# Will this change to a Trainium2 kernel pass its check?

The kernel runs 3 model parts in a row (qformer, siglip, santa) on the 8 cores of one Trainium2 chip. It is written with Tile and Bass and kept as a source tree under src/, which a build step joins into one file. The check builds it, runs it in the instruction-level simulator with the race detector on, and compares the outputs with a reference. The source before the change passes.

## The change

~~~diff
--- a/src/common/norm.py
+++ b/src/common/norm.py
@@ -46,12 +46,12 @@
         fill.pop(0)(s)
     pe.wait(a)
     a = pe.did(chain(nc, var, [(ones[:], sq[:, j, :]) for j in [*range(own), *range(twice)]]))
-    if fill:
-        fill.pop(0)(s)
     act.wait(a)
     a = act.did(nc.scalar.activation(rstd, var, ACT.Ln, scale=1.0 / (128 * n), bias=k.consts.eps(eps)))
     act.wait(a)
     a = act.did(nc.scalar.activation(rstd, rstd, ACT.Exp, scale=-0.5))
+    if fill:
+        fill.pop(0)(s)
     dve.wait(a, g)
     return out, dve.did(nc.vector.tensor_tensor(out, out, over(rstd, n), ALU.mult))
 
--- a/src/common/setup.py
+++ b/src/common/setup.py
@@ -17,6 +17,7 @@
         nc.vector.wait_ge(k.eye_sem, 16)
         s.dve.did(nc.vector.tensor_copy(c.ident[:], c.id32[:]))
         c.fill(k, s)
+        k.warm.fill(k, s)
         heads.zeros(k, s, p)
         s.pool.settle()
         s.pool.did(nc.gpsimd.memset(k.stack3.raw[:], 0.0))
--- /dev/null
+++ b/src/common/warm.py
@@ -0,0 +1,11 @@
+BANK = 7
+class Warm:
+    def __init__(self, put, dtype):
+        self.source = put("warm", [128, 512], dtype)
+    def fill(self, k, s):
+        s.pool.settle()
+        return s.pool.did(k.nc.gpsimd.memset(self.source[:], 1.0))
+def warm(k, n):
+    for _ in range(n):
+        k.nc.tensor.matmul(k.arena.bank(BANK), lhsT=k.consts.ones[:], rhs=k.warm.source[:], start=True, stop=True)
+
--- a/src/qformer/layer.py
+++ b/src/qformer/layer.py
@@ -3,32 +3,38 @@
 from src.common.lines import Section
 from src.common.matmul import blocks_of, fold
 from src.common.out_proj import project
+from src.common.warm import warm
 from src.qformer import cross_attention, heads, inputs, memory, residual, self_attention
 from src.qformer.plan import CROSS, MEMORY, SELF
 ALU = mybir.AluOpType
 BLOCKS = (128, 128, 128)
 def self_half(k, p):
     with Section(k, "q_self") as s:
+        warm(k, 8)
         marks = inputs.turn_x(k, s, p)
-        a = k.stack.turn(k, s, 7)
+        a = k.stack.turn(k, s, 6)
         for line in (s.act, s.dve, s.pool):
             line.wait(a)
         b = heads.mask_bias(k, s, p, "q_b_q", 0)
         s.act.wait(b)
         marks = self_attention.project(k, s, p, marks)
-        own = lambda s: inputs.turn_own(k, s, p, 7, a)
-        fill = [lambda s: memory.turn(k, s, p, own(s))]
+        fill = [lambda s: memory.turn(k, s, p, inputs.turn_own(k, s, p, 6, a))]
         self_attention.run(k, s, p, marks, fill)
     k.x.scatter("mix0", p.mix_got[0][:], p.mix_give[:])
-def out_half(k, p, n, w, names, before=None, fill=()):
-    with Section(k, f"q_out{n}") as s:
-        if before:
-            before(s)
-        ps, a = project(k, s, w, lambda c: p.mix_got[n][:, c, :], 8, 6, 0)
-        residual.close(k, s, p, ps, a, names, fill)
-    k.x.gather(f"x{n}", p.x_all[n][:], p.x_give[:].rearrange("p j t -> p (j t)"))
+def first_out(k, p):
+    with Section(k, "q_out0") as s:
+        keys = lambda b, *tiles: memory.keys(k, s, p, b, tiles)
+        keys(0, 0, 1)
+        ps, a = project(k, s, p.w_o, lambda c: p.mix_got[0][:, c, :], 8, 6, 0)
+        marks = []
+        def rest(s):
+            memory.keys_out(k, s, p, 0, marks[-1])
+            memory.keys_out(k, s, p, 1, keys(1, 0, 1, 2, 3))
+        fill = [lambda s: keys(0, 2), lambda s: marks.append(keys(0, 3)), rest]
+        residual.close(k, s, p, ps, a, ("q_g_a", "q_b_a", None), fill)
+    k.x.gather("x0", p.x_all[0][:], p.x_give[:].rearrange("p j t -> p (j t)"))
+    k.x.scatter("k", p.kT[:], p.k_give[:])
 def values(k, p):
-    k.x.scatter("k", p.kT[:], p.k_give[:])
     with Section(k, "q_values") as s:
         a = k.stack2.turn(k, s, 5)
         s.dve.wait(a)
@@ -48,15 +54,17 @@
         marks = down(k, s, p.w_down, p.hid, marks, 6, BLOCKS, p.y_give, (3, 4, 5))
         s.hand(p.y_give, *marks)
         k.stack3.turn(k, s, 6)
+        warm(k, 12)
     k.x.scatter("y", p.y_got[:], p.y_give[:])
-def first_out(k, p):
-    fill = [lambda s: memory.keys(k, s, p, 1, (0, 1)), lambda s: memory.keys(k, s, p, 1, (2, 3))]
-    out_half(k, p, 0, p.w_o, ("q_g_a", "q_b_a", None), lambda s: memory.keys(k, s, p, 0, range(4)), fill)
-    values(k, p)
 def second_out(k, p):
-    out_half(k, p, 1, p.w_co, ("q_g_c", "q_b_c", "q_b_down"))
+    with Section(k, "q_out1") as s:
+        warm(k, 8)
+        ps, a = project(k, s, p.w_co, lambda c: p.mix_got[1][:, c, :], 8, 6, 0)
+        fill = [lambda s: warm(k, 2), lambda s: warm(k, 3), lambda s: warm(k, 14)]
+        residual.close(k, s, p, ps, a, ("q_g_c", "q_b_c", "q_b_down"), fill)
+    k.x.gather("x1", p.x_all[1][:], p.x_give[:].rearrange("p j t -> p (j t)"))
 def close(k, s, p):
     ps = k.arena.bank(0)[:, 0:192]
     a = s.pe.did(fold(k.nc, k.consts.ident, ps, p.y_got))
-    return residual.close(k, s, p, ps.rearrange("p (j t) -> p j t", t=32), a, ("q_g_m", "q_b_m", None), end=True)
+    return residual.close(k, s, p, ps.rearrange("p (j t) -> p j t", t=32), a, ("q_g_m", "q_b_m", None), [lambda s: warm(k, 2), lambda s: warm(k, 3), lambda s: warm(k, 4)], end=True)
 
--- a/src/qformer/memory.py
+++ b/src/qformer/memory.py
@@ -4,24 +4,24 @@
 def starts(c):
     return c // 2 * 192 + c % 2 * 64
 def turn(k, s, p, free):
-    for bank, (lo, hi) in zip(MEMORY, ((0, 8), (8, 11))):
-        if lo:
-            s.pe.wait(free)
-        ps, ins = turn_blocks(k, [p.mem_nat[:, 128 * j : 128 * j + 128] for j in range(lo, hi)], bank, 128)
+    for lo, hi in ((0, 8), (8, 11)):
+        s.pe.wait(free)
+        ps, ins = turn_blocks(k, [p.mem_nat[:, 128 * j : 128 * j + 128] for j in range(lo, hi)], MEMORY[0], 128)
         a = s.pe.did(ins)
         s.act.wait(a)
-        s.act.did(k.nc.scalar.copy(p.memT[:, lo:hi, :], ps))
+        free = s.act.did(k.nc.scalar.copy(p.memT[:, lo:hi, :], ps))
 def keys(k, s, p, b, tiles):
     nc, ps = k.nc, k.arena.bank(MEMORY[b])
     for t in tiles:
         at, here = starts(4 * b + t), ps[:, 128 * t : 128 * t + 128]
         chain(nc, here, [(p.w_ck[:, j, at : at + 128], p.memT[:, j, :]) for j in range(11)], stop=False)
         ins = nc.tensor.matmul(here, lhsT=p.rows[:, at : 128 + at], rhs=k.consts.ones[0:1, :], start=False, stop=True)
-    if 3 in tiles:
-        a = s.pe.did(ins)
-        s.act.wait(a)
-        a = s.act.did(nc.scalar.copy(p.k_give[:, 4 * b : 4 * b + 4, :], ps.rearrange("p (s r) -> p s r", r=128)))
-        s.hand(MEMORY[b], a)
+    return s.pe.did(ins)
+def keys_out(k, s, p, b, ready):
+    s.act.wait(ready)
+    ps = k.arena.bank(MEMORY[b])
+    a = s.act.did(k.nc.scalar.copy(p.k_give[:, 4 * b : 4 * b + 4, :], ps.rearrange("p (s r) -> p s r", r=128)))
+    s.hand(MEMORY[b], a)
 def values(k, s, p):
     nc = k.nc
     for b, bank in enumerate(MEMORY):
--- a/src/qformer/plan.py
+++ b/src/qformer/plan.py
@@ -1,8 +1,8 @@
 from src.common.arena import BF, F32
 from src.common.attend import Rings
 SELF = Rings(rows=(0, 1), shifted=(2, 3), sums=(5,), outputs=(4,))
-CROSS = Rings(rows=(0, 1), shifted=(2, 3), sums=(5, 7), outputs=(4, 6))
-MEMORY = (6, 7)
+CROSS = Rings(rows=(0, 1), shifted=(2, 3), sums=(5,), outputs=(4, 6))
+MEMORY = (6, 5)
 class Plan:
     def __init__(self, m):
         p = m.early.put
--- a/src/santa/layer.py
+++ b/src/santa/layer.py
@@ -3,7 +3,7 @@
 def turn_keys(k, p):
     with Section(k, "t_keys") as s:
         s.pool.did(k.nc.gpsimd.memset(p.q_got[:, 8:16, :], 0.0))
-        keys.turn(k, s, p, (4, 5, 6, 7))
+        keys.turn(k, s, p, (3, 4, 5, 6))
 def attention_half(k, p):
     dma = k.v_row_sem
     with Section(k, "t_new") as s:
@@ -18,7 +18,7 @@
 def out_half(k, p):
     nc, ones, ident = k.nc, k.consts.ones, k.consts.ident
     with Section(k, "t_out") as s:
-        ps = k.arena.bank(7)[0:96, 0:256]
+        ps = k.arena.bank(0)[0:96, 0:256]
         nc.tensor.matmul(ps, lhsT=ones[0:1, 0:96], rhs=p.rows[:, 128:384], start=True, stop=False)
         res = p.res_got[:].rearrange("p c (b i) -> p (c b) i", i=2)
         for i in range(2):
--- a/src/schedule.py
+++ b/src/schedule.py
@@ -7,6 +7,7 @@
 from src.common.rows_out import natural, store
 from src.common.setup import more_vectors, setup
 from src.common.stream import Stream
+from src.common.warm import Warm
 from src.common.vectors import Columns, Stack
 from src.qformer import layer as qformer
 from src.qformer import load as qformer_load
@@ -43,7 +44,7 @@
         self.stack, self.stack2, self.stack3 = Stack(put, "stack", 21), Stack(put, "stack2", 40), Stack(put, "stack3", 100)
         columns = Columns(self.stack, self.stack2, self.stack3)
         self.col, self.wide = columns.col, columns.wide
-        self.stream = Stream(self)
+        self.stream, self.warm = Stream(self), Warm(put, BF)
         self.y0_all = self.nc.dram_tensor("y0_all", [256, 768], BF)
         self.y1_all = self.nc.dram_tensor("y1_all", [256, 1152], BF)
 def between(k, p, s):
--- a/src/siglip/attention.py
+++ b/src/siglip/attention.py
@@ -9,7 +9,7 @@
 def project(k, s, p):
     nc, pe = k.nc, s.pe
     marks = []
-    for i, bank in enumerate((4, 5, 6, 7)):
+    for i, bank in enumerate((4, 5, 6, 3)):
         ps = k.arena.bank(bank)[0:108, 0:256]
         a = pe.did(chain(nc, ps, [(p.w_qkv[:, j, i, :], blocks_of(p.x_all[0], 32, j)) for j in range(9)]))
         bias = k.col(f"s_pack{i}", parts=108)
--- a/src/siglip/layer.py
+++ b/src/siglip/layer.py
@@ -3,6 +3,7 @@
 from src.common.lines import Section
 from src.common.matmul import blocks_of, fold
 from src.common.out_proj import project
+from src.common.warm import warm
 from src.siglip import attention as heads
 from src.siglip import residual
 from src.siglip.config import FF_BLOCKS
@@ -13,6 +14,7 @@
 def attention(k, p):
     with Section(k, "s_attention") as s:
         heads.run(k, s, p)
+        warm(k, 10)
     k.x.scatter("s_mix", p.mix_got[:], p.mix_give[:])
 def out(k, p):
     with Section(k, "s_out") as s:
@@ -27,6 +29,7 @@
         marks = up(k, s, p.w_up, lambda j: blocks_of(p.x_all[1], 32, j), 9, FF_BLOCKS, lambda m: bias(k, m), p.hid, (0, 1, 2))
         marks = down(k, s, p.w_down, p.hid, marks, 9, FF_BLOCKS, p.y_give, (3, 4, 5, 6))
         s.hand(p.y_give, *marks)
+        warm(k, 12)
     k.x.scatter("s_y", p.y_got[:], p.y_give[:])
 def close(k, s, p):
     ps = k.arena.bank(0)[:, 0:288]
--- a/src/siglip/plan.py
+++ b/src/siglip/plan.py
@@ -1,6 +1,6 @@
 from src.common.arena import BF, F32
 from src.common.attend import Rings
-ATTEND = Rings(rows=(0, 1), shifted=(2, 3), sums=(5,), outputs=(6, 7))
+ATTEND = Rings(rows=(0, 1), shifted=(2, 3), sums=(5,), outputs=(6, 4))
 class Plan:
     def __init__(self, m):
         p = m.siglip.put
--- a/src/siglip/residual.py
+++ b/src/siglip/residual.py
@@ -1,5 +1,6 @@
 from concourse import mybir
 from src.common.norm import layer_norm, total
+from src.common.warm import warm
 ALU = mybir.AluOpType
 def enter(k, s, p, y0T, ready):
     nc, wide = k.nc, k.wide
@@ -11,7 +12,7 @@
         s.dve.did(nc.vector.tensor_tensor(p.xb[:, lo:hi, :], y0T[:, 0 : hi - lo, :], wide("s_b_o", 32, lo, hi), ALU.add))
 def middle(k, s, p, ps, ready):
     nc, wide = k.nc, k.wide
-    out, a = layer_norm(k, s, total(k, ps, p.xb, p.r), [ready], 9, 0, 32, 1e-6, lambda lo, hi: wide("s_g_m", 32, lo, hi), 1)
+    out, a = layer_norm(k, s, total(k, ps, p.xb, p.r), [ready], 9, 0, 32, 1e-6, lambda lo, hi: wide("s_g_m", 32, lo, hi), 1, [lambda s: warm(k, 2), lambda s: warm(k, 3), lambda s: warm(k, 14)])
     s.dve.wait(a)
     a = s.dve.did(nc.vector.tensor_tensor(p.x_give[:], out, wide("s_b_m", 32), ALU.add))
     s.hand(p.x_give, a)
~~~

## Review

The diff moves PSUM banks, adds writes to bank 7 through warm, and moves the second bank of MEMORY from 7 to 5. Which lines of src use MEMORY, CROSS, bank or hand?

~~~text
$ grep -rnE 'MEMORY|CROSS|SELF\b|ATTEND|bank\(|\.hand\(|\.turn\(|layer_norm\(|Section\(|turn_own' src
src/schedule.py:50:    with Section(k, "q_end") as sec:
src/schedule.py:57:    with Section(k, "s_end") as sec:
src/common/turn.py:5:    ps = k.arena.bank(bank, BF)[:, 0 : n * rows].rearrange("p (j r) -> p j r", r=rows)
src/common/turn.py:12:    ps = k.arena.bank(bank, BF)[0:cols, 0 : 128 * n]
src/common/norm.py:16:def layer_norm(k, s, x, ready, own, twice, width, eps, gain, bank, fill=()):
src/common/norm.py:23:    mean, var = (k.arena.bank(b)[:, 0:width] for b in (bank, bank + 1))
src/common/arena.py:28:    def bank(self, i, dtype=F32):
src/common/rows_out.py:4:    with Section(k, name) as s:
src/common/setup.py:8:    with Section(k, "setup") as s:
src/common/setup.py:25:    with Section(k, name) as s:
src/common/vectors.py:16:        ps = k.arena.bank(bank, BF)[:, 0 : self.rows]
src/common/ffn.py:8:        ps = k.arena.bank(banks[m % len(banks)])[0:n, 0:256]
src/common/ffn.py:21:        ps = k.arena.bank(banks[i % len(banks)])[:, 0 : 256 * n]
src/common/out_proj.py:5:    ps = k.arena.bank(bank)[:, 0 : nb * 32].rearrange("p (j t) -> p j t", t=32)
src/common/attend.py:26:            ps = k.arena.bank(rings.rows[i % len(rings.rows)])[:, 0 : 128 * each]
src/common/attend.py:43:            ps = k.arena.bank(rings.shifted[i % len(rings.shifted)])[:, 0 : 128 * each]
src/common/attend.py:57:        total = k.arena.bank(rings.sums[u % len(rings.sums)])[:, 0:128]
src/common/attend.py:68:        o = k.arena.bank(rings.outputs[u % len(rings.outputs)])[0:parts, 0:128]
src/qformer/self_attention.py:6:from src.qformer.plan import SELF
src/qformer/self_attention.py:11:    kps, qps = a.bank(3)[:, 0:256], a.bank(4)[:, 0:256]
src/qformer/self_attention.py:12:    vps = a.bank(5)[:, 0:256].rearrange("p (t c) -> p t c", c=128)
src/qformer/self_attention.py:28:    a = attend(k, s, units, 2, (value, [values]), SCALE, SELF, k.attn.views(3, 2), heads.finish(k, s, p), fill)
src/qformer/self_attention.py:29:    s.hand(p.mix_give, a)
src/qformer/layer.py:7:from src.qformer.plan import CROSS, MEMORY, SELF
src/qformer/layer.py:11:    with Section(k, "q_self") as s:
src/qformer/layer.py:13:        a = k.stack.turn(k, s, 7)
src/qformer/layer.py:19:        own = lambda s: inputs.turn_own(k, s, p, 7, a)
src/qformer/layer.py:20:        fill = [lambda s: memory.turn(k, s, p, own(s))]
src/qformer/layer.py:24:    with Section(k, f"q_out{n}") as s:
src/qformer/layer.py:32:    with Section(k, "q_values") as s:
src/qformer/layer.py:33:        a = k.stack2.turn(k, s, 5)
src/qformer/layer.py:41:    with Section(k, "q_cross") as s:
src/qformer/layer.py:45:    with Section(k, "q_ffn") as s:
src/qformer/layer.py:49:        s.hand(p.y_give, *marks)
src/qformer/layer.py:50:        k.stack3.turn(k, s, 6)
src/qformer/layer.py:59:    ps = k.arena.bank(0)[:, 0:192]
src/qformer/inputs.py:15:def turn_own(k, s, p, bank, free):
src/qformer/plan.py:3:SELF = Rings(rows=(0, 1), shifted=(2, 3), sums=(5,), outputs=(4,))
src/qformer/plan.py:4:CROSS = Rings(rows=(0, 1), shifted=(2, 3), sums=(5, 7), outputs=(4, 6))
src/qformer/plan.py:5:MEMORY = (6, 7)
(88 lines in all)
~~~

The result listed the users of banks but stopped at 40 of 88 lines; bank numbers come, among other places, from plan.py and from call arguments in layer.py. In what order do the schedule's sections run, and where is Warm's source placed relative to other allocations in schedule.py, which the diff changes?

~~~text
$ cat -n src/schedule.py | sed -n '20,99p'
20	from src.siglip import residual as siglip_residual
21	from src.siglip.pack import pack
22	from src.siglip.plan import Plan as SiglipPlan
23	NAMES = ("k", "v", "mix0", "x0", "mix1", "x1", "y", "y0", "s_x0", "s_mix", "s_x1", "s_y", "y1", "t_res", "t_h", "t_q", "t_mix", "t_y")
24	class Memory:
25	    def __init__(self, a):
26	        self.kept = a.region("kept", 25 * 1024)
27	        self.early = a.region("early", 42752)
28	        self.outs = a.region("outs", 24576)
29	        self.siglip = a.region("siglip", 29120)
30	        self.santa = a.region("santa", 24576)
31	        self.work = a.region("work", 62 * 1024)
32	        self.last = self.work.again(36 * 1024)
33	class State:
34	    def __init__(self, tc, ins, outs):
35	        self.tc, self.nc, self.ins, self.outs = tc, tc.nc, ins, outs
36	        self.arena = Arena(self.nc)
37	        self.memory = m = Memory(self.arena)
38	        put = m.kept.put
39	        self.sems = {n: tc.alloc_semaphore("line_" + n) for n in ("pe", "act", "dve", "pool")}
40	        self.eye_sem, self.setup_sem, self.v_row_sem = (tc.alloc_semaphore(n) for n in ("eye", "setup", "v_row"))
41	        self.vector_sems = [tc.alloc_semaphore(f"vectors{i}") for i in range(2)]
42	        self.consts, self.norm, self.attn = Consts(self, put), Norm(put), Scratch(put)
43	        self.stack, self.stack2, self.stack3 = Stack(put, "stack", 21), Stack(put, "stack2", 40), Stack(put, "stack3", 100)
44	        columns = Columns(self.stack, self.stack2, self.stack3)
45	        self.col, self.wide = columns.col, columns.wide
46	        self.stream = Stream(self)
47	        self.y0_all = self.nc.dram_tensor("y0_all", [256, 768], BF)
48	        self.y1_all = self.nc.dram_tensor("y1_all", [256, 1152], BF)
49	def between(k, p, s):
50	    with Section(k, "q_end") as sec:
51	        a = qformer.close(k, sec, p)
52	        siglip_residual.enter(k, sec, s, p.y0T, a)
53	    k.x.gather("s_x0", s.x_all[0][:], siglip.flat(s.x_give))
54	    natural(k, "y0_rows", p.y0T, p.y0, 6, (3,))
55	    k.x.gather_rows("y0", k.y0_all[:, :], p.y0[:])
56	def last(k, s, t):
57	    with Section(k, "s_end") as sec:
58	        santa_residual.enter(k, sec, t, s.y1T, siglip.close(k, sec, s))
59	    k.x.gather("t_h", t.h_all[:], siglip.flat(t.h_give))
60	    k.x.scatter("t_res", t.res_got[:], t.res_give[:].rearrange("p (s f) -> p s f", s=8))
61	    natural(k, "y1_rows", s.y1T, s.y1, 9, (4, 5))
62	    k.x.gather_rows("y1", k.y1_all[:, :], s.y1[:])
63	def run(tc, ins, outs):
64	    k = State(tc, ins, outs)
65	    m, st = k.memory, k.stream
66	    p, s, t = QformerPlan(m), SiglipPlan(m), SantaPlan(m)
67	    with tc.manual_schedule():
68	        k.x = Exchanges(k, NAMES, [*p.shared(), *s.shared(), *t.shared(), k.y0_all, k.y1_all])
69	        qformer_load.tokens(k, p, st)
70	        setup(k, p)
71	        pid = k.nc.sync.partition_id()
72	        qformer_load.first(k, p, st, pid)
73	        qformer.self_half(k, p)
74	        more_vectors(k, "vectors2", k.nc.scalar, k.vector_sems[0], k.stack2, qformer_load.later_vectors(k, p, k.stack2))
75	        st.after(p.mix_got[0])
76	        qformer_load.cross(k, p, st, pid)
77	        qformer.first_out(k, p)
78	        st.after(p.x_all[0])
79	        qformer_load.late(k, p, st)
80	        siglip_load.vectors(k, k.stack3)
81	        more_vectors(k, "vectors3", k.nc.sync, k.vector_sems[1], k.stack3, santa_load.vectors(k, t, k.stack3))
82	        qformer.cross_half(k, p)
83	        st.after(p.mix_got[1])
84	        siglip_load.loads(k, s, st)
85	        qformer.second_out(k, p)
86	        st.after(p.x_all[1])
87	        siglip_load.ffn_weights(k, s, st, ("w_up",))
88	        qformer.ffn(k, p, lambda sec: pack(k, sec, s))
89	        st.after(p.y_got)
90	        siglip_load.out_weights(k, s, st)
91	        between(k, p, s)
92	        st.after(s.x_all[0])
93	        siglip_load.ffn_weights(k, s, st, ("w_down",))
94	        santa_load.cache(k, "k_past", t.k_nat, st)
95	        siglip.attention(k, s)
96	        st.after(s.mix_got)
97	        santa_load.cache(k, "v_past", t.v_nat, st)
98	        santa_load.loads(k, t, st, ("w_k",))
99	        siglip.out(k, s)
~~~

The result gave the order (q_self, loads, first_out, loads, cross_half, second_out, ffn, between, siglip) and a kept region of 25 * 1024; Warm's source would be put there after the stacks. The new first_out no longer calls values. Does layer.py call values elsewhere?

~~~text
$ cat -n src/qformer/layer.py | sed -n '1,65p'
1	from concourse import mybir
2	from src.common.ffn import down, up
3	from src.common.lines import Section
4	from src.common.matmul import blocks_of, fold
5	from src.common.out_proj import project
6	from src.qformer import cross_attention, heads, inputs, memory, residual, self_attention
7	from src.qformer.plan import CROSS, MEMORY, SELF
8	ALU = mybir.AluOpType
9	BLOCKS = (128, 128, 128)
10	def self_half(k, p):
11	    with Section(k, "q_self") as s:
12	        marks = inputs.turn_x(k, s, p)
13	        a = k.stack.turn(k, s, 7)
14	        for line in (s.act, s.dve, s.pool):
15	            line.wait(a)
16	        b = heads.mask_bias(k, s, p, "q_b_q", 0)
17	        s.act.wait(b)
18	        marks = self_attention.project(k, s, p, marks)
19	        own = lambda s: inputs.turn_own(k, s, p, 7, a)
20	        fill = [lambda s: memory.turn(k, s, p, own(s))]
21	        self_attention.run(k, s, p, marks, fill)
22	    k.x.scatter("mix0", p.mix_got[0][:], p.mix_give[:])
23	def out_half(k, p, n, w, names, before=None, fill=()):
24	    with Section(k, f"q_out{n}") as s:
25	        if before:
26	            before(s)
27	        ps, a = project(k, s, w, lambda c: p.mix_got[n][:, c, :], 8, 6, 0)
28	        residual.close(k, s, p, ps, a, names, fill)
29	    k.x.gather(f"x{n}", p.x_all[n][:], p.x_give[:].rearrange("p j t -> p (j t)"))
30	def values(k, p):
31	    k.x.scatter("k", p.kT[:], p.k_give[:])
32	    with Section(k, "q_values") as s:
33	        a = k.stack2.turn(k, s, 5)
34	        s.dve.wait(a)
35	        s.dve.did(k.nc.vector.tensor_tensor(p.xb[:], p.xb[:], k.wide("q_b_co", 32), ALU.add))
36	        s.pool.wait(a)
37	        heads.mask_bias(k, s, p, "q_b_cq", 1)
38	        memory.values(k, s, p)
39	    k.x.scatter("v", p.v[:], p.v_give[:])
40	def cross_half(k, p):
41	    with Section(k, "q_cross") as s:
42	        cross_attention.run(k, s, p)
43	    k.x.scatter("mix1", p.mix_got[1][:], p.mix_give[:])
44	def ffn(k, p, beside):
45	    with Section(k, "q_ffn") as s:
46	        beside(s)
47	        marks = up(k, s, p.w_up, lambda j: blocks_of(p.x_all[1], 32, j), 6, BLOCKS, lambda m: k.col("q_b_up", m), p.hid, (0, 1, 2))
48	        marks = down(k, s, p.w_down, p.hid, marks, 6, BLOCKS, p.y_give, (3, 4, 5))
49	        s.hand(p.y_give, *marks)
50	        k.stack3.turn(k, s, 6)
51	    k.x.scatter("y", p.y_got[:], p.y_give[:])
52	def first_out(k, p):
53	    fill = [lambda s: memory.keys(k, s, p, 1, (0, 1)), lambda s: memory.keys(k, s, p, 1, (2, 3))]
54	    out_half(k, p, 0, p.w_o, ("q_g_a", "q_b_a", None), lambda s: memory.keys(k, s, p, 0, range(4)), fill)
55	    values(k, p)
56	def second_out(k, p):
57	    out_half(k, p, 1, p.w_co, ("q_g_c", "q_b_c", "q_b_down"))
58	def close(k, s, p):
59	    ps = k.arena.bank(0)[:, 0:192]
60	    a = s.pe.did(fold(k.nc, k.consts.ident, ps, p.y_got))
61	    return residual.close(k, s, p, ps.rearrange("p (j t) -> p j t", t=32), a, ("q_g_m", "q_b_m", None), end=True)
~~~

The result shows values called at layer.py line 55, inside the old first_out, and by neither cross_half nor schedule.py lines 72 to 99; the diff deletes that call. Does any other line of src call it, and which lines read p.v, v_give, stack2 or the exchange named v?

~~~text
$ grep -rnE '\bvalues\(|p\.v\b|v_give|stack2|"v"|self\.v\b' src
src/main.py:6:    for n in ("q", "k", "v"):
src/schedule.py:23:NAMES = ("k", "v", "mix0", "x0", "mix1", "x1", "y", "y0", "s_x0", "s_mix", "s_x1", "s_y", "y1", "t_res", "t_h", "t_q", "t_mix", "t_y")
src/schedule.py:43:        self.stack, self.stack2, self.stack3 = Stack(put, "stack", 21), Stack(put, "stack2", 40), Stack(put, "stack3", 100)
src/schedule.py:44:        columns = Columns(self.stack, self.stack2, self.stack3)
src/schedule.py:74:        more_vectors(k, "vectors2", k.nc.scalar, k.vector_sems[0], k.stack2, qformer_load.later_vectors(k, p, k.stack2))
src/qformer/layer.py:30:def values(k, p):
src/qformer/layer.py:33:        a = k.stack2.turn(k, s, 5)
src/qformer/layer.py:38:        memory.values(k, s, p)
src/qformer/layer.py:39:    k.x.scatter("v", p.v[:], p.v_give[:])
src/qformer/layer.py:55:    values(k, p)
src/qformer/plan.py:28:        self.v = p("v", [128, 8, 128], BF)
src/qformer/plan.py:31:        self.k_give, self.v_give = p("k_give", [128, 8, 128], BF), p("v_give", [128, 8, 128], BF)
src/qformer/plan.py:42:        return [self.kT, self.v, *self.mix_got, *self.x_all, self.y_got]
src/qformer/memory.py:25:def values(k, s, p):
src/qformer/memory.py:31:        give = p.v_give[:].rearrange("p (j e) c -> p j e c", e=2)
src/qformer/cross_attention.py:12:    a = attend(k, s, units, 8, (lambda u, t: p.v[:, t, :], []), SCALE, CROSS, k.attn.views(3, 8), heads.finish(k, s, p))
src/build.py:68:        self.imports = list(dict.fromkeys([m for m, _, _ in self.names.values()] + list(self.modules.values())))
src/build.py:170:    for m in LOADED.values():
src/siglip/plan.py:11:        self.w_raw = [p(f"s_raw_{n}", [128, 9, 144], BF) for n in ("q", "k", "v")]
src/siglip/plan.py:21:        self.v = p("s_v", [128, 2, 144], BF)
src/siglip/attention.py:31:    return s.act.did(k.nc.scalar.copy(p.v[:].rearrange("p t (i c) -> p t i c", c=36), ps[:, :, :, 8:44]))
src/siglip/attention.py:37:    value = lambda u, t: p.v[:, t, 72 * (u // 2) : 72 * (u // 2) + 72]
~~~

The call of values that the diff deletes is at layer.py line 55 and cross_half at line 42 calls cross_attention.run, whose text is not yet printed. What does cross_attention.run read first, and does it call values itself or wait for the v exchange?

~~~text
$ cat -n src/qformer/cross_attention.py | sed -n '1,40p'
1	from src.common.attend import attend
2	from src.common.matmul import blocks_of, chain
3	from src.qformer import heads
4	from src.qformer.config import SCALE
5	from src.qformer.plan import CROSS
6	def run(k, s, p):
7	    ps = k.arena.bank(5)[:, 0:256]
8	    a = s.pe.did(chain(k.nc, ps, [(p.w_cq[:, j, :], blocks_of(p.x_all[0], 32, j)) for j in range(6)]))
9	    marks = heads.queries(k, s, p, ps, a, "q_b_cq", 1)
10	    kT = p.kT[:].rearrange("p r c -> p (r c)")
11	    units = [(p.qz[:, u, :], kT, marks[u]) for u in range(3)]
12	    a = attend(k, s, units, 8, (lambda u, t: p.v[:, t, :], []), SCALE, CROSS, k.attn.views(3, 8), heads.finish(k, s, p))
13	    s.hand(p.mix_give, a)
~~~

The grep shows layer.py line 55 as the sole call of values, and cross_attention.py lines 6 to 13 neither call it nor name v's exchange, yet line 12 reads p.v. Open hazards: unwritten p.v and stack2, a kept region overflow, refused build, lost bank waits. How do put, hand, wait, Section and the Stack and Exchanges code state their checks?

~~~text
$ grep -rnE 'put\(|put =|def |assert|raise |alloc_semaphore|wait_ge|alloc_sbuf|region' src/common
src/common/turn.py:2:def turn_blocks(k, views, bank, rows):
src/common/turn.py:4:    assert n * rows <= 1024
src/common/turn.py:9:def turn_back(k, views, bank, cols):
src/common/turn.py:11:    assert n <= 8
src/common/norm.py:7:    def __init__(self, put):
src/common/norm.py:8:        self.cen, self.out, self.sq = put("n_cen", [128, 288], F32), put("n_out", [128, 288], F32), put("n_sq", [128, 288], BF)
src/common/norm.py:9:        self.near, self.rstd = put("n_near", [128, 288], BF), put("n_rstd", [128, 32], F32)
src/common/norm.py:10:def total(k, ps, xb, r):
src/common/norm.py:11:    def make(view):
src/common/norm.py:16:def layer_norm(k, s, x, ready, own, twice, width, eps, gain, bank, fill=()):
src/common/arena.py:7:    def __init__(self, nc):
src/common/arena.py:10:        self.slab = nc.alloc_sbuf_tensor("slab", [128, SLAB], mybir.dt.uint8)
src/common/arena.py:14:    def at(self, name, shape, dtype, offset):
src/common/arena.py:19:        assert end <= SLAB, f"{name} ends at {end}, past the slab"
src/common/arena.py:20:        t = self.nc.alloc_sbuf_tensor_at(name, list(shape), dtype, offset=self.base + offset)
src/common/arena.py:23:    def region(self, name, size):
src/common/arena.py:26:        assert self.top <= SLAB, f"{name} ends at {self.top}"
src/common/arena.py:28:    def bank(self, i, dtype=F32):
src/common/arena.py:32:    def __init__(self, arena, name, start, size):
src/common/arena.py:34:    def put(self, name, shape, dtype):
src/common/arena.py:36:        assert self.top <= self.start + self.size, f"{name} ends at {self.top - self.start} of {self.size} in {self.name}"
src/common/arena.py:38:    def again(self, offset=0):
src/common/rows_out.py:3:def natural(k, name, srcT, nat, n, banks):
src/common/rows_out.py:11:def store(k, out, rows):
src/common/lines.py:3:    def __init__(self, engine, sem):
src/common/lines.py:5:    def did(self, ins):
src/common/lines.py:9:    def wait(self, *marks):
src/common/lines.py:11:            self.engine.wait_ge(line.sem, n)
src/common/lines.py:12:    def settle(self):
src/common/lines.py:14:            self.engine.wait_ge(self.sem, self.n)
src/common/lines.py:16:    def __init__(self, k, name):
src/common/lines.py:22:    def hand(self, tensor, *marks):
src/common/lines.py:27:    def counted(self, sem, total, *tensors):
src/common/lines.py:30:    def __enter__(self):
src/common/lines.py:34:    def __exit__(self, kind, value, trace):
src/common/stream.py:3:    def __init__(self, k):
src/common/stream.py:5:        self.ring = [k.tc.alloc_semaphore(f"ring{i}") for i in range(SLOTS)]
src/common/stream.py:6:    def load(self, tensor, *parts):
src/common/stream.py:16:    def after(self, buffer):
src/common/setup.py:4:def setup(k, p):
(81 lines in all)
~~~

The result showed arena.py line 36 asserting a region's top, norm.py's tiles, and lines.py's wait and hand, but not the exchange class. Which other tiles does kept hold, and where is the exchange class with its scatter defined? The 1024 bytes of Warm (512 BF columns) must fit.

~~~text
$ grep -rnE '= put\(|put\("|put\(f|put\(name|class (Exchanges|Consts|Scratch|Stack|Columns|Stream|Section)|SLAB =|def scatter|def gather' src
src/common/norm.py:8:        self.cen, self.out, self.sq = put("n_cen", [128, 288], F32), put("n_out", [128, 288], F32), put("n_sq", [128, 288], BF)
src/common/norm.py:9:        self.near, self.rstd = put("n_near", [128, 288], BF), put("n_rstd", [128, 32], F32)
src/common/arena.py:5:SLAB = 206 * 1024
src/common/lines.py:15:class Section:
src/common/stream.py:2:class Stream:
src/common/consts.py:4:class Consts:
src/common/consts.py:6:        self.id32, self.ident = put("id32", [128, 128], F32), put("ident", [128, 128], BF)
src/common/consts.py:7:        self.ones = put("ones", [128, 128], BF)
src/common/consts.py:8:        self.epses = put("epses", [128, 2], F32)
src/common/vectors.py:3:class Stack:
src/common/vectors.py:6:        self.raw = put(name + "_raw", [rows, 128], dtype)
src/common/vectors.py:7:        self.cols = put(name + "_cols", [128, rows], F32)
src/common/vectors.py:20:class Columns:
src/common/exchange.py:2:class Exchanges:
src/common/exchange.py:11:    def gather(self, name, got, given):
src/common/exchange.py:13:    def gather_rows(self, name, got, given):
src/common/exchange.py:15:    def scatter(self, name, got, given):
src/common/attend.py:82:class Scratch:
src/common/attend.py:84:        self.diag, self.pT = put("a_diag", [128, 4, 128], BF), put("a_pT", [128, 24, 128], BF)
src/common/attend.py:85:        self.maxes, self.recip = put("a_maxes", [128, 8], F32), put("a_recip", [128, 512], F32)
src/siglip/plan.py:12:        self.w_o = m.early.again().put("s_w_o", [72, 16, 1152], BF)
~~~

Lines.py holds the engine line, Section, hand and counted, found by the grep of src/common. Does a Section hand its section's writes to later sections?

~~~text
$ cat -n src/common/lines.py | sed -n '1,50p'
1	import re
2	class Line:
3	    def __init__(self, engine, sem):
4	        self.engine, self.sem, self.n = engine, sem, 0
5	    def did(self, ins):
6	        ins.then_inc(self.sem, 1)
7	        self.n += 1
8	        return self, self.n
9	    def wait(self, *marks):
10	        for line, n in marks:
11	            self.engine.wait_ge(line.sem, n)
12	    def settle(self):
13	        if self.n:
14	            self.engine.wait_ge(self.sem, self.n)
15	class Section:
16	    def __init__(self, k, name):
17	        self.k, self.name, self.done, self.handed = k, name, {}, set()
18	        nc = k.nc
19	        self.pe, self.act = Line(nc.tensor, k.sems["pe"]), Line(nc.scalar, k.sems["act"])
20	        self.dve, self.pool = Line(nc.vector, k.sems["dve"]), Line(nc.gpsimd, k.sems["pool"])
21	        self.lines = self.pe, self.act, self.dve, self.pool
22	    def hand(self, tensor, *marks):
23	        tensor = self.k.arena.psum[tensor] if isinstance(tensor, int) else tensor
24	        for line, n in marks:
25	            self.done.setdefault((line.sem, n), []).append(tensor[:])
26	        self.handed.add(tensor.name)
27	    def counted(self, sem, total, *tensors):
28	        self.done[(sem, total)] = [t[:] for t in tensors]
29	        self.handed |= {t.name for t in tensors}
30	    def __enter__(self):
31	        self.guard = self.k.tc.tile_critical(name=self.name, done=self.done)
32	        self.guard.__enter__()
33	        return self
34	    def __exit__(self, kind, value, trace):
35	        if kind is None:
36	            body = " ".join(map(str, self.k.nc.cur_bb.bb.instructions))
37	            named = dict.fromkeys(re.findall(r"sym_ap\(([^)]*)\)", body))
38	            tensors = self.k.arena.tensors
39	            rest = [tensors[n][:] for n in named if n in tensors and n not in self.handed]
40	            for line in self.lines:
41	                if line.n:
42	                    self.done.setdefault((line.sem, line.n), []).extend(rest)
43	        return self.guard.__exit__(kind, value, trace)
~~~

The grep before gave some of kept's tiles: consts 1032 bytes, norm 3584, scratch 9248; this alone does not settle whether Warm's 1024 fits in 25600. Section passes tile_critical a done map (lines.py line 31). In exchange.py, which the grep pointed to, does omitting the v scatter block another exchange or a count?

~~~text
$ cat -n src/common/exchange.py | sed -n '1,60p'
1	ALL = [list(range(8))]
2	class Exchanges:
3	    def __init__(self, k, names, shared):
4	        self.k = k
5	        self.manager = k.tc.collective(replica_groups=ALL, shared_outs=[t[:] for t in shared], sems=len(names))
6	        self.c = self.manager.__enter__()
7	        self.sem = dict(zip(names, self.c.sems))
8	    def _send(self, name, got, given, **pattern):
9	        inc = self.c.remote_dma_broadcast_einops(got, given, remote_sem=self.sem[name], **pattern)
10	        self.c.wait_inc(self.sem[name], inc, acquire=[got])
11	    def gather(self, name, got, given):
12	        self._send(name, got, given, repeat="R p f -> S p R f")
13	    def gather_rows(self, name, got, given):
14	        self._send(name, got, given, repeat="R p f -> S (R p) f")
15	    def scatter(self, name, got, given):
16	        self._send(name, got, given, rearrange="R p S f -> S p R f")
17	    def close(self):
18	        self.manager.__exit__(None, None, None)
~~~

Without values, layer.py line 37's mask_bias for slot 1 also never runs, while cross_attention.py line 9 passes q_b_cq and 1 to heads.queries. Which tile does queries in heads.py read, and does zeros write it?

~~~text
$ cat -n src/qformer/heads.py | sed -n '1,60p'
1	from concourse import mybir
2	ALU = mybir.AluOpType
3	ACT = mybir.ActivationFunctionType
4	def queries(k, s, p, ps, ready, name, which):
5	    nc, act, dve, col, m = k.nc, s.act, s.dve, k.col, k.col("mask")
6	    low, up = slice(0, 64), slice(64, 128)
7	    dve.wait(ready)
8	    a = dve.did(nc.vector.tensor_scalar(p.qz[low, 0, :], ps[low, 0:128], col(name, parts=64), None, ALU.add))
9	    act.wait(ready)
10	    b = act.did(nc.scalar.activation(p.qz[up, 1, :], ps[up, 128:256], ACT.Identity, bias=col(name, parts=64, start=64)))
11	    c = dve.did(nc.vector.tensor_scalar(p.qz[low, 2, :], ps[low, 128:256], col(name, parts=64), m[low, :], ALU.add, ALU.mult))
12	    bias = p.masked_bias[up, which : which + 1]
13	    d = act.did(nc.scalar.activation(p.qz[up, 2, :], ps[up, 0:128], ACT.Identity, bias=bias, scale=m[up, :]))
14	    return [a], [b], [c, d]
15	def zeros(k, s, p):
16	    for rows, u in ((slice(64, 128), 0), (slice(0, 64), 1)):
17	        s.pool.settle()
18	        s.pool.did(k.nc.gpsimd.memset(p.qz[rows, u, :], 0.0))
19	def mask_bias(k, s, p, name, which):
20	    s.pool.settle()
21	    return s.pool.did(k.nc.gpsimd.tensor_tensor(p.masked_bias[:, which : which + 1], k.col(name), k.col("mask"), ALU.mult))
22	def finish(k, s, p):
23	    nc, dve, m = k.nc, s.dve, k.col("mask")
24	    g = p.mix_give[:].rearrange("p s t -> p (s t)")
25	    def run(u, o, r, marks):
26	        dve.wait(*marks)
27	        if u < 2:
28	            rows = slice(64 * u, 64 * u + 64)
29	            return dve.did(nc.vector.tensor_tensor(g[rows, 128 * u : 128 * u + 128], o[rows, :], r[rows, :], ALU.mult))
30	        for rows, cols in ((slice(0, 64), slice(128, 256)), (slice(64, 128), slice(0, 128))):
31	            a = dve.did(nc.vector.scalar_tensor_tensor(g[rows, cols], o[rows, :], m[rows, :], r[rows, :], ALU.mult, ALU.mult))
32	        return a
33	    return run
~~~

Line 12 of cross_attention.py would read p.v, whose writer is the v scatter at layer.py line 39. Does Tile in lib refuse at build a read of a tile that no earlier instruction wrote, or does the library leave that to the simulator's run?

~~~text
$ grep -rnE '[Uu]ninit|never written|unwritten|before (it is|being) written|not been written|read.before.write|no writer' lib/concourse
(library or docs, not printed)
~~~

exchange.py lines 8 to 10 send and wait per name, with a semaphore for each. heads.py lines 8 to 13 read col(q_b_cq) and masked_bias slot 1. The library exposes an uninitialised-read check, on by default. Which stack holds q_b_cq, and which lines write its cols or masked_bias?

~~~text
$ grep -rnE 'q_b_cq|q_b_co|masked_bias|self\.cols|\.cols\b|mask_bias\(|def later_vectors' src
src/common/vectors.py:7:        self.cols = put(name + "_cols", [128, rows], F32)
src/common/vectors.py:19:        return s.dve.did(k.nc.vector.tensor_copy(self.cols[:], ps))
src/common/vectors.py:24:        return next((st.cols, *st.at[name]) for st in self.stacks if name in st.at)
src/qformer/layer.py:16:        b = heads.mask_bias(k, s, p, "q_b_q", 0)
src/qformer/layer.py:35:        s.dve.did(k.nc.vector.tensor_tensor(p.xb[:], p.xb[:], k.wide("q_b_co", 32), ALU.add))
src/qformer/layer.py:37:        heads.mask_bias(k, s, p, "q_b_cq", 1)
src/qformer/plan.py:25:        self.masked_bias = p("masked_bias", [128, 2], F32)
src/qformer/load.py:17:def later_vectors(k, p, stack):
src/qformer/load.py:19:    stack.add("q_b_cq", i["qformer_b_cq"][own_columns(k.act_pid)], 1)
src/qformer/heads.py:12:    bias = p.masked_bias[up, which : which + 1]
src/qformer/heads.py:19:def mask_bias(k, s, p, name, which):
src/qformer/heads.py:21:    return s.pool.did(k.nc.gpsimd.tensor_tensor(p.masked_bias[:, which : which + 1], k.col(name), k.col("mask"), ALU.mult))
src/qformer/cross_attention.py:9:    marks = heads.queries(k, s, p, ps, a, "q_b_cq", 1)
~~~

The last result answers: load.py lines 17 to 19 add q_b_cq to the stack passed, which is stack2 at schedule.py line 74; vectors.py line 19 writes cols, inside a turn, and layer.py line 37 alone writes masked_bias slot 1. The turn of stack2 and the write of slot 1 ran through values, whose call is deleted; the add did not. What does the changed kernel do when q_cross reads stack2's columns?

## Verdict

1. The change moves PSUM banks, adds warm matmuls on bank 7, splits keys, and rewrites first_out. 2. Before, first_out called values (layer.py:55), the single call of it that the grep over src found. schedule.py:72-99 does not call it and the diff adds no call. 3. Weightiest risk: values held stack2.turn (layer.py:33), the q_b_co addition (35), mask_bias slot 1 (37), memory.values (38) and the v scatter (39). Now none of these is issued. 4. heads.py:8-13 reads col("q_b_cq") in q_cross. load.py:19 puts that in stack2 (schedule.py:74), whose cols are written by vectors.py:19 in turn. heads.py:12-13 reads masked_bias[up, 1], and cross_attention.py:12 reads p.v. These bytes are unwritten. 5. Exchanges: exchange.py:8-10 sends and waits per name with its own semaphore, so the missing v opens no wait there; likely no deadlock. 6. Kept region: consts 1032, norm 3584 and scratch 9248 bytes were read; stack raw dtype was not, so the fit of Warm's 1024 in 25600 is likely, not closed. 7. Still open: bank 5, 6 and 7 reuse, the moved norm fill, and whether the build refuses the unwritten tiles; bass_interp_rust.pyi shows a run-time check on by default. Outcome: the read of unwritten SBUF in q_cross most likely fires first.

Forecast: bad read.

## The check

~~~text
tile_stack_qformer_siglip_santa.py: 42 modules, 1273 lines
E   concourse.bass_interp.WorkerFailure: Worker process crashed during simulation: 1 (exit code 1), 3 (exit code 1), 4 (exit code 1), 5 (exit code 1), 7 (exit code 1)
E   Worker 1 raised RuntimeError: Attempt to read data for sbuf tensor timed_kernel/stack2_cols_110 (id: 23) accessed memory that's uninitialized [len(self.mem_ids) = 108]
E   caused by RuntimeError: in instruction I-747: OpDebugInfo(OpDebugInfoData { op_name: None, tensorizer_id: None, filename: Some("tile_stack_qformer_siglip_santa.py"), lineno: Some(327), bass_funcname: Some("qformer_heads__queries"), kernel_name: Some("test_tile_stack_qformer_siglip_santa:timed_kernel"), 
E   (The other workers' errors are in this exception's `raised`, and on stderr.)
1 failed
~~~

## Finding the cause

The check stopped on stack2_cols in qformer_heads__queries, so the deleted call of values is the cause as traced. Restoring it puts memory.values on MEMORY's banks 6 and 5, while stack2.turn is given 5. Does memory.values write bank 5 behind a wait on the copy that reads the turn?

~~~text
$ cat -n src/qformer/memory.py | sed -n '1,50p'
1	from src.common.matmul import chain
2	from src.common.turn import turn_blocks
3	from src.qformer.plan import MEMORY
4	def starts(c):
5	    return c // 2 * 192 + c % 2 * 64
6	def turn(k, s, p, free):
7	    for lo, hi in ((0, 8), (8, 11)):
8	        s.pe.wait(free)
9	        ps, ins = turn_blocks(k, [p.mem_nat[:, 128 * j : 128 * j + 128] for j in range(lo, hi)], MEMORY[0], 128)
10	        a = s.pe.did(ins)
11	        s.act.wait(a)
12	        free = s.act.did(k.nc.scalar.copy(p.memT[:, lo:hi, :], ps))
13	def keys(k, s, p, b, tiles):
14	    nc, ps = k.nc, k.arena.bank(MEMORY[b])
15	    for t in tiles:
16	        at, here = starts(4 * b + t), ps[:, 128 * t : 128 * t + 128]
17	        chain(nc, here, [(p.w_ck[:, j, at : at + 128], p.memT[:, j, :]) for j in range(11)], stop=False)
18	        ins = nc.tensor.matmul(here, lhsT=p.rows[:, at : 128 + at], rhs=k.consts.ones[0:1, :], start=False, stop=True)
19	    return s.pe.did(ins)
20	def keys_out(k, s, p, b, ready):
21	    s.act.wait(ready)
22	    ps = k.arena.bank(MEMORY[b])
23	    a = s.act.did(k.nc.scalar.copy(p.k_give[:, 4 * b : 4 * b + 4, :], ps.rearrange("p (s r) -> p s r", r=128)))
24	    s.hand(MEMORY[b], a)
25	def values(k, s, p):
26	    nc = k.nc
27	    for b, bank in enumerate(MEMORY):
28	        ps = k.arena.bank(bank)[:, 0:384]
29	        chain(nc, ps, [(p.memT[:, j, :], p.w_cv[:, j, 384 * b : 384 * b + 384]) for j in range(11)], stop=False)
30	        a = s.pe.did(nc.tensor.matmul(ps, lhsT=k.consts.ones[0:1, :], rhs=p.rows[:, 768 + 384 * b : 1152 + 384 * b], start=False, stop=True))
31	        give = p.v_give[:].rearrange("p (j e) c -> p j e c", e=2)
32	        line, copy = (s.dve, nc.vector.tensor_copy) if b else (s.act, nc.scalar.copy)
33	        line.wait(a)
34	        for e in range(2):
35	            line.did(copy(give[:, 2 * b : 2 * b + 2, e, :], ps.rearrange("p (j c) -> p j c", c=192)[:, :, 64 * e : 64 * e + 128]))
~~~

memory.py's lines decide the writer side of bank 5; vectors.py lines 7 to 19 hold the turn's transpose and its copy on s.dve. Which engine writes and which reads the turn's bank, and what mark does turn return for a later writer to wait on?

~~~text
$ cat -n src/common/vectors.py | sed -n '1,35p'
1	from src.common.arena import BF, F32
2	from src.common.lines import Section
3	class Stack:
4	    def __init__(self, put, name, rows, dtype=BF):
5	        self.rows, self.used, self.at, self.parts = rows, 0, {}, []
6	        self.raw = put(name + "_raw", [rows, 128], dtype)
7	        self.cols = put(name + "_cols", [128, rows], F32)
8	    def add(self, name, src, rows, width=128, start=0, same_rows=False):
9	        if not same_rows:
10	            self.at[name] = (self.used, rows)
11	            self.used += rows
12	        r0 = self.at[name][0]
13	        assert self.used <= self.rows, name
14	        self.parts.append((self.raw[r0 : r0 + rows, start : start + width], src.rearrange("(r w) -> r w", w=width)))
15	    def turn(self, k, s, bank):
16	        ps = k.arena.bank(bank, BF)[:, 0 : self.rows]
17	        a = s.pe.did(k.nc.tensor.transpose(ps, self.raw[:], k.consts.ident[0 : self.rows, 0 : self.rows]))
18	        s.dve.wait(a)
19	        return s.dve.did(k.nc.vector.tensor_copy(self.cols[:], ps))
20	class Columns:
21	    def __init__(self, *stacks):
22	        self.stacks = stacks
23	    def find(self, name):
24	        return next((st.cols, *st.at[name]) for st in self.stacks if name in st.at)
25	    def col(self, name, i=0, parts=128, start=0):
26	        cols, c, _ = self.find(name)
27	        return cols[start : start + parts, c + i : c + i + 1]
28	    def wide(self, name, width, lo=0, hi=None):
29	        cols, c, rows = self.find(name)
30	        hi = rows if hi is None else hi
31	        return cols[:, c + lo : c + hi].unsqueeze(2).broadcast_to([128, hi - lo, width])
~~~

The call of values has to be put back in a place of the changed tree. What do the changed first_out, values and cross_half contain, line by line, and does values still take its stack2 turn on bank 5?

~~~text
$ cat -n src/qformer/layer.py | sed -n '8,70p'
8	from src.qformer.plan import CROSS, MEMORY, SELF
9	ALU = mybir.AluOpType
10	BLOCKS = (128, 128, 128)
11	def self_half(k, p):
12	    with Section(k, "q_self") as s:
13	        warm(k, 8)
14	        marks = inputs.turn_x(k, s, p)
15	        a = k.stack.turn(k, s, 6)
16	        for line in (s.act, s.dve, s.pool):
17	            line.wait(a)
18	        b = heads.mask_bias(k, s, p, "q_b_q", 0)
19	        s.act.wait(b)
20	        marks = self_attention.project(k, s, p, marks)
21	        fill = [lambda s: memory.turn(k, s, p, inputs.turn_own(k, s, p, 6, a))]
22	        self_attention.run(k, s, p, marks, fill)
23	    k.x.scatter("mix0", p.mix_got[0][:], p.mix_give[:])
24	def first_out(k, p):
25	    with Section(k, "q_out0") as s:
26	        keys = lambda b, *tiles: memory.keys(k, s, p, b, tiles)
27	        keys(0, 0, 1)
28	        ps, a = project(k, s, p.w_o, lambda c: p.mix_got[0][:, c, :], 8, 6, 0)
29	        marks = []
30	        def rest(s):
31	            memory.keys_out(k, s, p, 0, marks[-1])
32	            memory.keys_out(k, s, p, 1, keys(1, 0, 1, 2, 3))
33	        fill = [lambda s: keys(0, 2), lambda s: marks.append(keys(0, 3)), rest]
34	        residual.close(k, s, p, ps, a, ("q_g_a", "q_b_a", None), fill)
35	    k.x.gather("x0", p.x_all[0][:], p.x_give[:].rearrange("p j t -> p (j t)"))
36	    k.x.scatter("k", p.kT[:], p.k_give[:])
37	def values(k, p):
38	    with Section(k, "q_values") as s:
39	        a = k.stack2.turn(k, s, 5)
40	        s.dve.wait(a)
41	        s.dve.did(k.nc.vector.tensor_tensor(p.xb[:], p.xb[:], k.wide("q_b_co", 32), ALU.add))
42	        s.pool.wait(a)
43	        heads.mask_bias(k, s, p, "q_b_cq", 1)
44	        memory.values(k, s, p)
45	    k.x.scatter("v", p.v[:], p.v_give[:])
46	def cross_half(k, p):
47	    with Section(k, "q_cross") as s:
48	        cross_attention.run(k, s, p)
49	    k.x.scatter("mix1", p.mix_got[1][:], p.mix_give[:])
50	def ffn(k, p, beside):
51	    with Section(k, "q_ffn") as s:
52	        beside(s)
53	        marks = up(k, s, p.w_up, lambda j: blocks_of(p.x_all[1], 32, j), 6, BLOCKS, lambda m: k.col("q_b_up", m), p.hid, (0, 1, 2))
54	        marks = down(k, s, p.w_down, p.hid, marks, 6, BLOCKS, p.y_give, (3, 4, 5))
55	        s.hand(p.y_give, *marks)
56	        k.stack3.turn(k, s, 6)
57	        warm(k, 12)
58	    k.x.scatter("y", p.y_got[:], p.y_give[:])
59	def second_out(k, p):
60	    with Section(k, "q_out1") as s:
61	        warm(k, 8)
62	        ps, a = project(k, s, p.w_co, lambda c: p.mix_got[1][:, c, :], 8, 6, 0)
63	        fill = [lambda s: warm(k, 2), lambda s: warm(k, 3), lambda s: warm(k, 14)]
64	        residual.close(k, s, p, ps, a, ("q_g_c", "q_b_c", "q_b_down"), fill)
65	    k.x.gather("x1", p.x_all[1][:], p.x_give[:].rearrange("p j t -> p (j t)"))
66	def close(k, s, p):
67	    ps = k.arena.bank(0)[:, 0:192]
68	    a = s.pe.did(fold(k.nc, k.consts.ident, ps, p.y_got))
69	    return residual.close(k, s, p, ps.rearrange("p (j t) -> p j t", t=32), a, ("q_g_m", "q_b_m", None), [lambda s: warm(k, 2), lambda s: warm(k, 3), lambda s: warm(k, 4)], end=True)
~~~

In memory.py lines 27 to 30, PE writes bank 6 then bank 5 with no wait on the DVE copy of vectors.py line 19, so a turn on 5 is unordered. With sums=(5,) in CROSS, how does attend make a second unit wait before PE rewrites its sums bank?

~~~text
$ cat -n src/common/attend.py | sed -n '14,86p'
14	    diag, pT, maxes, recip = scratch
15	    pieces = -(-tiles // 4)
16	    each = tiles // pieces
17	    value, value_marks = values
18	    fill, read, turned, exped, freed, summed = list(fill), [], [], [], [], []
19	    def maxima(u):
20	        q, keys, ready = units[u]
21	        pe.wait(*ready)
22	        for c in range(pieces):
23	            i = u * pieces + c
24	            if i >= len(rings.rows):
25	                pe.wait(read[i - len(rings.rows)])
26	            ps = k.arena.bank(rings.rows[i % len(rings.rows)])[:, 0 : 128 * each]
27	            a = pe.did(nc.tensor.matmul(ps, lhsT=q, rhs=keys[:, 128 * each * c : 128 * each * (c + 1)], start=True, stop=True))
28	            dve.wait(a)
29	            read.append(dve.did(nc.vector.tensor_reduce(maxes[:, 2 * u + c : 2 * u + c + 1], ps, mybir.AxisListType.X, ALU.max)))
30	        top, a = maxes[:, 2 * u : 2 * u + 1], read[-1]
31	        if pieces == 2:
32	            dve.wait(a)
33	            a = dve.did(nc.vector.tensor_tensor(top, top, maxes[:, 2 * u + 1 : 2 * u + 2], ALU.max))
34	        dve.wait(a)
35	        turned.append(dve.did(nc.vector.tensor_scalar(diag[:, u, :], ident[:], top, -1.0, ALU.mult, ALU.mult)))
36	    def weights(u):
37	        q, keys, _ = units[u]
38	        pe.wait(turned[u])
39	        for c in range(pieces):
40	            i = u * pieces + c
41	            if i >= len(rings.shifted):
42	                pe.wait(exped[i - len(rings.shifted)])
43	            ps = k.arena.bank(rings.shifted[i % len(rings.shifted)])[:, 0 : 128 * each]
44	            shift = diag[:, u, :].unsqueeze(1).broadcast_to([128, each, 128])
45	            nc.tensor.matmul(ps, lhsT=ones[:], rhs=shift, start=True, stop=False)
46	            for t in range(each):
47	                at = 128 * (each * c + t)
48	                ins = nc.tensor.matmul(ps[:, 128 * t : 128 * t + 128], lhsT=keys[:, at : at + 128], rhs=q, start=False, stop=t == each - 1)
49	            a = pe.did(ins)
50	            act.wait(a)
51	            exped.append(act.did(nc.scalar.activation(pT[:, u, each * c : each * (c + 1), :], ps, ACT.Exp, scale=scale)))
52	    def weigh(u):
53	        if u >= len(rings.sums):
54	            pe.wait(summed[u - len(rings.sums)])
55	        if u >= len(rings.outputs):
56	            pe.wait(freed[u - len(rings.outputs)])
57	        total = k.arena.bank(rings.sums[u % len(rings.sums)])[:, 0:128]
58	        for c in range(pieces):
59	            pe.wait(exped[u * pieces + c])
60	            pairs = [(ones[:], pT[:, u, t, :]) for t in range(each * c, each * (c + 1))]
61	            ins = chain(nc, total, pairs, start=c == 0, stop=c == pieces - 1)
62	        a = pe.did(ins)
63	        r = recip[:, 128 * (u % 4) : 128 * (u % 4) + 128]
64	        dve.wait(a)
65	        summed.append(dve.did(nc.vector.reciprocal(r, total)))
66	        pe.wait(*value_marks)
67	        parts = value(u, 0).shape[1]
68	        o = k.arena.bank(rings.outputs[u % len(rings.outputs)])[0:parts, 0:128]
69	        a = pe.did(chain(nc, o, [(value(u, t), pT[:, u, t, :]) for t in range(tiles)]))
70	        freed.append(finish(u, o, r, (summed[u], a)))
71	    n = len(units)
72	    for step in range(n + 2):
73	        if step < n:
74	            maxima(step)
75	        if fill:
76	            fill.pop(0)(s)
77	        if 0 <= step - 1 < n:
78	            weights(step - 1)
79	        if 0 <= step - 2:
80	            weigh(step - 2)
81	    return freed[-1]
82	class Scratch:
83	    def __init__(self, put):
84	        self.diag, self.pT = put("a_diag", [128, 4, 128], BF), put("a_pT", [128, 24, 128], BF)
85	        self.maxes, self.recip = put("a_maxes", [128, 8], F32), put("a_recip", [128, 512], F32)
86	        self.tensors = [self.diag, self.pT, self.maxes, self.recip]
~~~

A bank that memory.values does not write is sought for the stack2 turn in q_values, and lines.py line 23 indexes arena.psum by bank number. Does arena.py allocate each PSUM bank as its own named tensor?

~~~text
$ cat -n src/common/arena.py | sed -n '1,42p'
1	from concourse import mybir
2	BF = mybir.dt.bfloat16
3	F32 = mybir.dt.float32
4	SIZE = {BF: 2, F32: 4}
5	SLAB = 206 * 1024
6	class Arena:
7	    def __init__(self, nc):
8	        self.nc = nc
9	        self.base = (nc.sbuf_base + 31) // 32 * 32
10	        self.slab = nc.alloc_sbuf_tensor("slab", [128, SLAB], mybir.dt.uint8)
11	        self.top = 0
12	        self.psum = [nc.alloc_psum_tensor(f"bank{i}", [128, 512], F32) for i in range(8)]
13	        self.tensors = {t.name: t for t in self.psum}
14	    def at(self, name, shape, dtype, offset):
15	        n = SIZE[dtype]
16	        for s in shape[1:]:
17	            n *= s
18	        end = offset + (n + 31) // 32 * 32
19	        assert end <= SLAB, f"{name} ends at {end}, past the slab"
20	        t = self.nc.alloc_sbuf_tensor_at(name, list(shape), dtype, offset=self.base + offset)
21	        self.tensors[t.name] = t
22	        return t, end
23	    def region(self, name, size):
24	        r = Region(self, name, self.top, size)
25	        self.top += size
26	        assert self.top <= SLAB, f"{name} ends at {self.top}"
27	        return r
28	    def bank(self, i, dtype=F32):
29	        ap = self.psum[i][:]
30	        return ap if dtype == F32 else ap.bitcast(dtype)
31	class Region:
32	    def __init__(self, arena, name, start, size):
33	        self.arena, self.name, self.start, self.size, self.top = arena, name, start, size, start
34	    def put(self, name, shape, dtype):
35	        t, self.top = self.arena.at(name, shape, dtype, self.top)
36	        assert self.top <= self.start + self.size, f"{name} ends at {self.top - self.start} of {self.size} in {self.name}"
37	        return t
38	    def again(self, offset=0):
39	        return Region(self.arena, self.name, self.start + offset, self.size - offset)
~~~

The changed kernel raised on stack2_cols in q_cross. Does the whole check.log name any other tensor, race or failure besides stack2_cols, from another worker, that a restored call of values would not cure?

~~~text
$ grep -rnE 'raised|Race|uninitialized|conflict|Deadlock|deadlock|caused by' check.log
33:RuntimeError: Attempt to read data for sbuf tensor timed_kernel/stack2_cols_110 (id: 23) accessed memory that's uninitialized [len(self.mem_ids) = 108]
51:RuntimeError: Attempt to read data for sbuf tensor timed_kernel/stack2_cols_110 (id: 23) accessed memory that's uninitialized [len(self.mem_ids) = 108]
69:RuntimeError: Attempt to read data for sbuf tensor timed_kernel/stack2_cols_110 (id: 23) accessed memory that's uninitialized [len(self.mem_ids) = 108]
87:RuntimeError: Attempt to read data for sbuf tensor timed_kernel/stack2_cols_110 (id: 23) accessed memory that's uninitialized [len(self.mem_ids) = 108]
105:RuntimeError: Attempt to read data for sbuf tensor timed_kernel/stack2_cols_110 (id: 23) accessed memory that's uninitialized [len(self.mem_ids) = 108]
120:E   Worker 1 raised RuntimeError: Attempt to read data for sbuf tensor timed_kernel/stack2_cols_110 (id: 23) accessed memory that's uninitialized [len(self.mem_ids) = 108]
121:E   caused by RuntimeError: in instruction I-747: OpDebugInfo(OpDebugInfoData { op_name: None, tensorizer_id: None, filename: Some("tile_stack_qformer_siglip_santa.py"), lineno: Some(327), bass_funcname: Some("qformer_heads__queries"), kernel_name: Some("test_tile_stack_qformer_si
122:E   (The other workers' errors are in this exception's `raised`, and on stderr.)
~~~

The lines of check.log that the grep printed name stack2_cols alone. arena.py line 12 gives each bank its own tensor, and attend.py lines 53 and 54 make PE wait on summed before the one sums bank is reused. In q_values a stack2 turn on bank 5 would be unordered with memory.values. Does the kernel pass with values called and the turn on bank 4?

The message names stack2_cols, uninitialized, read in qformer_heads__queries: heads.py lines 8 to 11 read col("q_b_cq") there. vectors.py line 19 writes these columns in Stack.turn, and stack2.turn stands in values (layer.py line 39). The change rewrote first_out without its last line, values(k, p), and no line of schedule.py 72 to 99 calls it, so q_values was never issued. masked_bias slot 1 and the v scatter into p.v went with it. Restoring the call alone would open a second fault of the change: MEMORY is now (6, 5), so memory.values has PE write bank 5 with no wait on the DVE copy of the stack2 turn, also on bank 5. The turn therefore moves to bank 4, which memory.values does not write.

~~~diff
--- a/src/qformer/layer.py
+++ b/src/qformer/layer.py
@@ -34,9 +34,10 @@
         residual.close(k, s, p, ps, a, ("q_g_a", "q_b_a", None), fill)
     k.x.gather("x0", p.x_all[0][:], p.x_give[:].rearrange("p j t -> p (j t)"))
     k.x.scatter("k", p.kT[:], p.k_give[:])
+    values(k, p)
 def values(k, p):
     with Section(k, "q_values") as s:
-        a = k.stack2.turn(k, s, 5)
+        a = k.stack2.turn(k, s, 4)
         s.dve.wait(a)
         s.dve.did(k.nc.vector.tensor_tensor(p.xb[:], p.xb[:], k.wide("q_b_co", 32), ALU.add))
         s.pool.wait(a)
~~~

The check likely passes: stack2_cols, masked_bias slot 1 and p.v are written before q_cross reads them, and the stack2 turn on bank 4 no longer meets the memory.values write of bank 5. A remaining risk is the untraced bank moves in the Siglip and Santa layers.

~~~text
tile_stack_qformer_siglip_santa.py: 42 modules, 1274 lines
Relative error of output 0 in the simulator: 3.462e-03
Relative error of output 1 in the simulator: 4.529e-03
Relative error of output 2 in the simulator: 5.235e-03
1 passed
~~~

The fix was run again with one part left out at a time (lines of the changed kernel):
- src/qformer/layer.py:37: needed; without it: E   concourse.bass_interp.WorkerFailure: Worker process crashed during simulation: 1 (exit code 1), 2 (exit code 1), 3 (exit code 1), 4 (exit code 1), 5 (exit code 1), 6 (exit code 1), 7 (exit code 1)
- src/qformer/layer.py:39: needed; without it: E   concourse.bass_interp.WorkerRaceCondition: Worker process crashed during simulation: 1 (exit code 1), 2 (exit code 1), 3 (exit code 1), 4 (exit code 1), 5 (exit code 1), 6 (exit code 1), 7 (exit c

## Why

The change rewrote first_out in src/qformer/layer.py without its last line, values(k, p), the single call of it in src. With it went stack2.turn, whose copy in vectors.py writes stack2_cols. The run stopped in qformer_heads__queries on uninitialized stack2_cols; with the call restored and the turn on bank 4, the check passed. Leaving out the call failed again.

The change had also set MEMORY to (6, 5). With the call restored but the turn left on bank 5, the run ended in WorkerRaceCondition. The printed line names no bank; memory.values writing bank 5 without a PE wait on the turn's DVE copy is the likely pair.

The kernel failed without q_values, and with its stack2 turn on a bank of MEMORY; it passed with q_values issued and that turn on a bank outside MEMORY.

Read before the verdict: src/schedule.py:20-99, src/qformer/layer.py:1-65, src/qformer/cross_attention.py:1-40, src/common/lines.py:1-50, src/common/exchange.py:1-60, src/qformer/heads.py:1-60.
